# Will this change to a Trainium2 kernel pass its check?

The kernel runs 3 model parts in a row (unet, mamba780, pythia1b) on the 8 cores of one Trainium2 chip. It is written with Tile and Bass and kept as a source tree under src/, which a build step joins into one file. The check builds it, runs it in the instruction-level simulator with the race detector on, and compares the outputs with a reference. The source before the change passes.

## The change

~~~diff
--- a/src/mamba/ssd.py
+++ b/src/mamba/ssd.py
@@ -4,7 +4,7 @@
 from src.mamba import proj
 from src.mamba.config import ORDER
 LANE = {2: 3, 0: 4, 1: 2}
-INSIDE, BEFORE, DECAY, TURNED = (0, 5, 0), (3, None, 3), (None, (1, 2), (1, 2)), (4, 4, 7)
+INSIDE, BEFORE, DECAY, TURNED = (0, 5, 0), (3, None, 2), (None, (1, 2), (1, 2)), (4, 4, 3)
 def wide(col):
     return col.unsqueeze(2).to_broadcast([128, 6, 64])
 def heads(ap):
@@ -29,6 +29,17 @@
     g.tensor_tensor(heads(m["vdt"][:, b]), heads(m["vT"][:, b]), wide(m["dt"][:, b]), ALU.mult).then_inc(s.pool)
     proj.skip(kit, b, slice(0, 384), 0, 6)
     return n._replace(pool=n.pool + 2)
+def decays(kit, n, i):
+    s, b = kit.s, ORDER[i]
+    kit.nc.tensor.wait_ge(s.act, n.act)
+    kit.nc.tensor.wait_ge(s.dve, n.dve)
+    proj.decays(kit, DECAY[i], b)
+    kit.nc.scalar.wait_ge(s.dve, n.dve)
+    proj.fades(kit, n, b, (1, 2), DECAY[i])
+    return n._replace(pe=n.pe + 2, act=n.act + 6)
+def links(kit, n, i, act):
+    proj.links(kit, ORDER[i], i % 2, act - 6)
+    return n._replace(dve=n.dve + 6)
 def quadratic(kit, n, i, values_at, links_at):
     nc, m, s = kit.nc, kit.m, kit.s
     pe, b = nc.tensor, ORDER[i]
@@ -42,11 +53,12 @@
     mm.then_inc(s.pe)
     if b:
         pe.matmul(kit.ps[BEFORE[i]][:, 0:384], m["uS"][:, 4, 128 * b : 128 * b + 128], m["H"][:, b - 1], start=True, stop=True).then_inc(s.pe)
-def gated(kit, n, i, groups):
+    return n._replace(pe=n.pe + (2 if b else 1))
+def gated(kit, n, i, group):
     v, m, s = kit.nc.vector, kit.m, kit.s
     b = ORDER[i]
     inside = kit.ps[INSIDE[i]][:, 0:384]
-    v.wait_ge(s.pe, groups[-1])
+    v.wait_ge(s.pe, group)
     if b:
         v.tensor_tensor(heads(m["t1"]), heads(kit.ps[BEFORE[i]][:, 0:384]), wide(m["elr"][:, b]), ALU.mult).then_inc(s.dve)
         v.wait_ge(s.dve, n.dve + 1)
@@ -56,24 +68,13 @@
     else:
         v.tensor_tensor(m["yb"], inside, m["sz"][:, b], ALU.mult).then_inc(s.dve)
     return n._replace(dve=n.dve + (3 if b else 1))
-def chunk(kit, n, i, values_at):
+def turned(kit, n, i, gated_at):
     nc, m, s = kit.nc, kit.m, kit.s
     pe, v, g, b = nc.tensor, nc.vector, nc.gpsimd, ORDER[i]
-    if i:
-        pe.wait_ge(s.act, n.act)
-        pe.wait_ge(s.dve, n.dve)
-        proj.decays(kit, DECAY[i], b)
-        kit.nc.scalar.wait_ge(s.dve, n.dve)
-        proj.fades(kit, n, b, (1, 2), DECAY[i])
-        proj.links(kit, b, i % 2, n.act)
-        n = n._replace(pe=n.pe + 2, act=n.act + 6, dve=n.dve + 6)
-    quadratic(kit, n, i, values_at, n.dve)
-    groups = [n.pe + 1, n.pe + 2] if b else [n.pe + 1]
-    n = gated(kit, n, i, groups)._replace(pe=groups[-1])
     ys = m["ys"][:, i]
-    nc.scalar.wait_ge(s.dve, n.dve)
+    nc.scalar.wait_ge(s.dve, gated_at)
     nc.scalar.activation(m["t1"], m["yb"], ACT.Square, accum_out=ys[:, 384:386].bitcast(F32)).then_inc(s.act)
-    pe.wait_ge(s.dve, n.dve)
+    pe.wait_ge(s.dve, gated_at)
     ps = kit.psb(TURNED[i])
     for k in range(3):
         mm = pe.transpose(ps[:, 128 * k : 128 * k + 128], m["yb"][:, k::3], m["identb"])
@@ -87,4 +88,11 @@
     g.wait_ge(s.dve, n.dve + 3)
     exchange.send(kit, LANE[b], m[f"Y{b}"].bitcast(F32), ys[:, 0:386].bitcast(F32))
     return n._replace(pe=n.pe + 1, act=n.act + 1, dve=n.dve + 3, sent=n.sent + 16)
+def chunk(kit, n, i, values_at):
+    if i:
+        n = decays(kit, n, i)
+        n = links(kit, n, i, n.act)
+    n = quadratic(kit, n, i, values_at, n.dve)
+    n = gated(kit, n, i, n.pe)
+    return turned(kit, n, i, n.dve)
 
--- a/src/pythia/attn.py
+++ b/src/pythia/attn.py
@@ -58,10 +58,10 @@
         mm = pe.matmul(kit.ps[6][0:32, 256:257], m["prod"][:, e], m["onesf"][:, 0:1], start=e == 0, stop=e == 1)
     mm.then_inc(s.pe)
     return n._replace(pe=n.pe + 1)
-def turn(kit, n):
+def turn(kit, n, scored):
     nc, m, s = kit.nc, kit.m, kit.s
     v = nc.vector
-    v.wait_ge(s.pe, n.pe)
+    v.wait_ge(s.pe, scored)
     v.tensor_copy(m["s32"][:, FIRST:], kit.ps[5][:, FIRST:32]).then_inc(s.dve)
     nc.tensor.wait_ge(s.dve, n.dve + 1)
     nc.tensor.transpose(kit.ps[6][0:32, 0:128], m["s32"], m["identf"]).then_inc(s.pe)
@@ -72,7 +72,7 @@
 def softmax(kit, n):
     nc, m, s = kit.nc, kit.m, kit.s
     v, sx, p = nc.vector, m["sx"], m["pr"][:, 0:129]
-    v.wait_ge(s.dve, n.dve)
+    v.wait_ge(s.dve, n.dve - 1)
     v.tensor_reduce(sx[:, 0:1], m["sall"][:, 0:129], AX.X, ALU.max, negate=True).then_inc(s.dve)
     v.wait_ge(s.dve, n.dve + 1)
     v.tensor_scalar_mul(sx[:, 1:2], sx[:, 0:1], 0.0625).then_inc(s.dve)
--- a/src/pythia/block.py
+++ b/src/pythia/block.py
@@ -1,17 +1,26 @@
 from src.mamba import out, ssd
 from src.pythia import attn, ffn, final, norm
 def project(kit, n):
-    ready = n.dve + 24
-    n = norm.run(kit, n)
+    ready, decayed = n.dve + 24, []
+    def decays(kit, n):
+        decayed.append(ssd.decays(kit, n, 2))
+        return decayed[0]
+    n = norm.run(kit, n, decays)
+    n = ssd.links(kit, n, 2, decayed[0].act)
     n = attn.project(kit, n, ready)
     return ffn.up(kit, n, ready + 16), n
 def attend(kit, n, qkv, values):
     up = n
+    n = ssd.quadratic(kit, n, 2, values, qkv.dve)
+    inside = n.pe
     n = attn.combine(kit, n, qkv.act, qkv.dve)
     combined = n.dve
-    n = ssd.chunk(kit, n, 2, values)
+    n = ssd.gated(kit, n, 2, inside)
+    gated = n.dve
     n = attn.scores(kit, n, combined)
-    n = attn.turn(kit, n)
+    scored = n.pe
+    n = ssd.turned(kit, n, 2, gated)
+    n = attn.turn(kit, n, scored)
     n = ffn.hidden(kit, n, up.act, up.dve)
     hid = n.act - 1
     n = attn.softmax(kit, n)
@@ -19,8 +28,8 @@
     ffn.down(kit, hid)
     n = attn.weighted(kit, n)
     n = attn.values(kit, n, n.dve)
-    mixed = n.dve
+    n = ffn.attended(kit, n, n.dve)
+    n = final.send(kit, n)
     n = out.run(kit, n, 1, 0)
-    n = ffn.attended(kit, n, mixed)
-    return final.run(kit, n)
+    return final.finish(kit, n)
 
--- a/src/pythia/final.py
+++ b/src/pythia/final.py
@@ -1,12 +1,15 @@
 from src.common import exchange
 from src.common.kit import ALU
 from src.pythia.config import FIRST
-def run(kit, n):
-    nc, m, s = kit.nc, kit.m, kit.s
-    v, pe, g = nc.vector, nc.tensor, nc.gpsimd
+def send(kit, n):
+    g, m, s = kit.nc.gpsimd, kit.m, kit.s
     g.wait_ge(s.credit[0], 48)
     g.wait_ge(s.dve, n.dve)
     exchange.send(kit, 0, m["GP"], m["part"].rearrange("p c t -> p (c t)"))
+    return n._replace(sent=n.sent + 16)
+def finish(kit, n):
+    nc, m, s = kit.nc, kit.m, kit.s
+    v, pe = nc.vector, nc.tensor
     ps = kit.ps[5][:, 0:384].rearrange("p (c t) -> p c t", c=16)
     for lo, hi in ((0, 12), (12, 16)):
         pe.matmul(ps[:, lo:hi], m["identb"], m["xs"][:, lo % 12 : lo % 12 + hi - lo, FIRST:], start=lo == 0, stop=False)
@@ -25,5 +28,5 @@
     v.tensor_copy(m["orow"][:, 0:1024], kit.psb(6)[0:24]).then_inc(s.dve)
     nc.scalar.wait_ge(s.pe, n.pe + 3)
     nc.scalar.copy(m["orow"][:, 1024:2048], kit.psb(0)[0:24]).then_inc(s.act)
-    return n._replace(pe=n.pe + 3, act=n.act + 1, dve=n.dve + 2, sent=n.sent + 16)
+    return n._replace(pe=n.pe + 3, act=n.act + 1, dve=n.dve + 2)
 
--- a/src/pythia/norm.py
+++ b/src/pythia/norm.py
@@ -1,4 +1,5 @@
 from src.common import params
+from src.common import pe as pe_warm
 from src.common.kit import ALU
 from src.pythia.config import BA, BD, BM, BO, EPS, GA, GM
 from src.pythia.weights import PARAM_LOADS
@@ -14,7 +15,7 @@
     nc.vector.wait_ge(s.dve, n.dve + 1)
     nc.vector.tensor_tensor(m["bsum"], m["pp"][:, BO : BO + 16], m["pp"][:, BD : BD + 16], ALU.add).then_inc(s.dve)
     return n._replace(pe=n.pe + 1, dve=n.dve + 2)
-def run(kit, n):
+def run(kit, n, between):
     nc, m, s = kit.nc, kit.m, kit.s
     v, pe = nc.vector, nc.tensor
     x, st = m["Z2"].rearrange("p r c -> p (r c)")[R], m["lst"][R]
@@ -28,6 +29,7 @@
     mm.then_inc(s.pe)
     nc.scalar.wait_ge(s.pe, n.pe + 1)
     nc.scalar.copy(m["xs"], raw.rearrange("p (t k) -> p t k", k=32)).then_inc(s.act)
+    then = between(kit, n._replace(pe=n.pe + 1, act=n.act + 1))
     for i in range(3):
         v.bn_stats(st[:, 6 * i : 6 * i + 6], x[:, 512 * i : 512 * i + 512]).then_inc(s.dve)
     v.wait_ge(s.dve, n.dve + 1)
@@ -45,10 +47,11 @@
             pe.wait_ge(s.pool, n.pool + 1)
         else:
             pe.wait_ge(s.dve, n.dve + 5)
+        pe_warm.warm(kit, 5, 6)
         mm = pe.matmul(rows[:, i], st[:, col : col + 1].to_broadcast([32, 128]), m["identf"][R, R], start=True, stop=True)
     mm.then_inc(s.pe)
     v.wait_ge(s.act, n.act + 1)
-    v.wait_ge(s.pe, n.pe + 2)
+    v.wait_ge(s.pe, then.pe + 1)
     v.tensor_tensor(m["xh"], m["xs"], rows[:, 0:1].to_broadcast([128, 12, 32]), ALU.subtract).then_inc(s.dve)
     v.wait_ge(s.dve, n.dve + 7)
     v.tensor_tensor(m["xh"], m["xh"], rows[:, 1:2].to_broadcast([128, 12, 32]), ALU.mult).then_inc(s.dve)
@@ -57,5 +60,6 @@
         for t in range(16):
             g, b = (m["pp"][:, i + t : i + t + 1] for i in (gain, shift))
             v.tensor_scalar(m[name][:, t], m["xh"][:, t % 12], g, b, ALU.mult, ALU.add).then_inc(s.dve)
-    return n._replace(pe=n.pe + 2, act=n.act + 1, dve=n.dve + 40, pool=n.pool + 1)
+    pe_warm.warm(kit, 5, 8)
+    return then._replace(pe=then.pe + 1, dve=n.dve + 40, pool=n.pool + 1)
 
--- a/src/unet/weights.py
+++ b/src/unet/weights.py
@@ -1,16 +1,20 @@
 from concourse import bass
 from src.common import stream
 from src.unet.config import C1, C2, HEAD_PARAMS, PARAMS, ROWS, WK, WQ, WV, X
+def row(kit, name):
+    vec = kit.ins["unet_" + name]
+    return vec if len(vec.shape) == 2 else vec.unsqueeze(0)
 def begin(kit):
-    nc, m, ins, q = kit.nc, kit.m, kit.ins, kit.nc.scalar
-    stream.issue(kit, X, [(m["xo"], ins["unet_x"].rearrange("(b p) c -> p b c", p=128))])
-    row = lambda name: ins["unet_" + name] if len(ins["unet_" + name].shape) == 2 else ins["unet_" + name].unsqueeze(0)
+    m = kit.m
+    stream.issue(kit, X, [(m["xo"], kit.ins["unet_x"].rearrange("(b p) c -> p b c", p=128))])
     for i, name in enumerate(PARAMS):
-        q.dma_start(out=m["urow"][i : i + 1], in_=row(name)).then_inc(kit.s.par[0], 16)
+        kit.nc.scalar.dma_start(out=m["urow"][i : i + 1], in_=row(kit, name)).then_inc(kit.s.par[0], 16)
+def biases(kit):
+    q, m = kit.nc.sync, kit.m
     for name, dst, i in ROWS:
-        q.dma_start(out=m[dst][i : i + 1], in_=row(name)).then_inc(kit.s.par[1], 16)
+        q.dma_start(out=m[dst][i : i + 1], in_=row(kit, name)).then_inc(kit.s.par[1], 16)
     for i, name in enumerate(HEAD_PARAMS):
-        vec = ins["unet_" + name].rearrange("(t k) -> t k", k=128)
+        vec = kit.ins["unet_" + name].rearrange("(t k) -> t k", k=128)
         q.dma_start(out=m["hrow"][10 * i : 10 * i + 10], in_=vec).then_inc(kit.s.par[1], 16)
 def conv(kit, name, at):
     dst, loads = kit.m[name], []
@@ -22,6 +26,7 @@
 def convs(kit):
     begin(kit)
     conv(kit, "c1", C1)
+    biases(kit)
     for lane in range(3):
         stream.hold(kit, kit.s.recv[lane], 32)
     conv(kit, "c2", C2)
~~~

## Review

Nothing has been read yet beyond the diff, which reorders the Mamba chunk work inside the Pythia block, moves PSUM banks and shifts bias loads to another queue. Which files make up src/, so that the definitions behind these calls can be opened?

~~~text
$ wc -l src/*
    1 src/NAME
  206 src/build.py
   23 src/common/arena.py
   49 src/common/consts.py
   11 src/common/exchange.py
   36 src/common/groupnorm.py
   35 src/common/kit.py
    6 src/common/params.py
    4 src/common/pe.py
   13 src/common/stream.py
   10 src/main.py
   22 src/mamba/block.py
   14 src/mamba/config.py
   33 src/mamba/handover.py
   35 src/mamba/out.py
   62 src/mamba/plan.py
   67 src/mamba/prenorm.py
  209 src/mamba/proj.py
   89 src/mamba/ssd.py
   39 src/mamba/weights.py
  112 src/pythia/attn.py
   25 src/pythia/block.py
   21 src/pythia/cache.py
   20 src/pythia/config.py
   68 src/pythia/ffn.py
   28 src/pythia/final.py
   60 src/pythia/norm.py
   44 src/pythia/plan.py
   27 src/pythia/weights.py
   77 src/schedule.py
  170 src/unet/attn.py
   17 src/unet/config.py
  109 src/unet/conv.py
   75 src/unet/intake.py
   47 src/unet/output.py
   41 src/unet/plan.py
   43 src/unet/share.py
   43 src/unet/weights.py
 1991 total
~~~

The listing gave 38 files, about 1991 lines, with src/mamba/ssd.py at 89 lines and src/pythia/attn.py at 112. What does src/mamba/ssd.py hold before the change, including its PSUM bank tuples, waits and increments?

~~~text
$ cat -n src/mamba/ssd.py | sed -n '1,80p'
1	from src.common import exchange
2	from src.common.arena import F32
3	from src.common.kit import ACT, ALU
4	from src.mamba import proj
5	from src.mamba.config import ORDER
6	LANE = {2: 3, 0: 4, 1: 2}
7	INSIDE, BEFORE, DECAY, TURNED = (0, 5, 0), (3, None, 3), (None, (1, 2), (1, 2)), (4, 4, 7)
8	def wide(col):
9	    return col.unsqueeze(2).to_broadcast([128, 6, 64])
10	def heads(ap):
11	    return ap.rearrange("p (h e) -> p h e", h=6)
12	def states(kit, n):
13	    nc, m, s = kit.nc, kit.m, kit.s
14	    v = nc.vector
15	    nc.tensor.wait_ge(s.act, n.act)
16	    nc.tensor.wait_ge(s.dve, n.dve)
17	    for b in range(2):
18	        mm = nc.tensor.matmul(kit.ps[6 + b][:, 0:384], m["pn"][:, b], m["vde"][:, b], start=True, stop=True)
19	    mm.then_inc(s.pe)
20	    v.wait_ge(s.pe, n.pe + 1)
21	    v.tensor_tensor(heads(m["t1"]), heads(kit.ps[6][:, 0:384]), wide(m["ec"][:, 1]), ALU.mult).then_inc(s.dve)
22	    v.wait_ge(s.dve, n.dve + 1)
23	    v.tensor_tensor(m["H"][:, 1], m["t1"], kit.ps[7][:, 0:384], ALU.add).then_inc(s.dve)
24	    nc.scalar.wait_ge(s.dve, n.dve + 1)
25	    nc.scalar.copy(m["H"][:, 0], kit.ps[6][:, 0:384]).then_inc(s.act)
26	    return n._replace(pe=n.pe + 1, act=n.act + 1, dve=n.dve + 2)
27	def values(kit, n, b):
28	    g, m, s = kit.nc.gpsimd, kit.m, kit.s
29	    g.tensor_tensor(heads(m["vdt"][:, b]), heads(m["vT"][:, b]), wide(m["dt"][:, b]), ALU.mult).then_inc(s.pool)
30	    proj.skip(kit, b, slice(0, 384), 0, 6)
31	    return n._replace(pool=n.pool + 2)
32	def quadratic(kit, n, i, values_at, links_at):
33	    nc, m, s = kit.nc, kit.m, kit.s
34	    pe, b = nc.tensor, ORDER[i]
35	    inside = kit.ps[INSIDE[i]][:, 0:384]
36	    pe.wait_ge(s.pool, values_at)
37	    pe.wait_ge(s.dve, links_at)
38	    pe.matmul(inside, m["identb"], m["vs"][:, b], start=True, stop=False)
39	    for h in range(6):
40	        part = slice(64 * h, 64 * h + 64)
41	        mm = pe.matmul(inside[:, part], m["lk"][:, i % 2, h], m["vdt"][:, b, part], start=False, stop=h == 5)
42	    mm.then_inc(s.pe)
43	    if b:
44	        pe.matmul(kit.ps[BEFORE[i]][:, 0:384], m["uS"][:, 4, 128 * b : 128 * b + 128], m["H"][:, b - 1], start=True, stop=True).then_inc(s.pe)
45	def gated(kit, n, i, groups):
46	    v, m, s = kit.nc.vector, kit.m, kit.s
47	    b = ORDER[i]
48	    inside = kit.ps[INSIDE[i]][:, 0:384]
49	    v.wait_ge(s.pe, groups[-1])
50	    if b:
51	        v.tensor_tensor(heads(m["t1"]), heads(kit.ps[BEFORE[i]][:, 0:384]), wide(m["elr"][:, b]), ALU.mult).then_inc(s.dve)
52	        v.wait_ge(s.dve, n.dve + 1)
53	        v.tensor_tensor(m["t1"], m["t1"], inside, ALU.add).then_inc(s.dve)
54	        v.wait_ge(s.dve, n.dve + 2)
55	        v.tensor_tensor(m["yb"], m["t1"], m["sz"][:, b], ALU.mult).then_inc(s.dve)
56	    else:
57	        v.tensor_tensor(m["yb"], inside, m["sz"][:, b], ALU.mult).then_inc(s.dve)
58	    return n._replace(dve=n.dve + (3 if b else 1))
59	def chunk(kit, n, i, values_at):
60	    nc, m, s = kit.nc, kit.m, kit.s
61	    pe, v, g, b = nc.tensor, nc.vector, nc.gpsimd, ORDER[i]
62	    if i:
63	        pe.wait_ge(s.act, n.act)
64	        pe.wait_ge(s.dve, n.dve)
65	        proj.decays(kit, DECAY[i], b)
66	        kit.nc.scalar.wait_ge(s.dve, n.dve)
67	        proj.fades(kit, n, b, (1, 2), DECAY[i])
68	        proj.links(kit, b, i % 2, n.act)
69	        n = n._replace(pe=n.pe + 2, act=n.act + 6, dve=n.dve + 6)
70	    quadratic(kit, n, i, values_at, n.dve)
71	    groups = [n.pe + 1, n.pe + 2] if b else [n.pe + 1]
72	    n = gated(kit, n, i, groups)._replace(pe=groups[-1])
73	    ys = m["ys"][:, i]
74	    nc.scalar.wait_ge(s.dve, n.dve)
75	    nc.scalar.activation(m["t1"], m["yb"], ACT.Square, accum_out=ys[:, 384:386].bitcast(F32)).then_inc(s.act)
76	    pe.wait_ge(s.dve, n.dve)
77	    ps = kit.psb(TURNED[i])
78	    for k in range(3):
79	        mm = pe.transpose(ps[:, 128 * k : 128 * k + 128], m["yb"][:, k::3], m["identb"])
80	    mm.then_inc(s.pe)
~~~

The listing named src/pythia/attn.py, whose turn and softmax waits the diff edits. What do its lines show of the banks, semaphore waits and counts around combine, scores, turn and softmax?

~~~text
$ cat -n src/pythia/attn.py | sed -n '1,80p'
1	from src.common.kit import ACT, ALU, AX
2	from src.pythia.config import FIRST, QKV, V
3	from src.pythia.weights import PARAM_LOADS
4	def project(kit, n, ready):
5	    nc, m, s = kit.nc, kit.m, kit.s
6	    v, pe = nc.vector, nc.tensor
7	    halves = ((kit.ps[5], 0, 512), (kit.ps[6][:, 0:256], 512, 768))
8	    for load in range(QKV, QKV + 3):
9	        pe.wait_ge(s.ring[load % 8], 16 * (load // 8 + 1))
10	    pe.wait_ge(s.par[4], 16 * PARAM_LOADS)
11	    for t in range(16):
12	        pe.wait_ge(s.dve, ready - 15 + t)
13	        g = slice(32 * (t % 4), 32 * (t % 4) + 32)
14	        for ps, a, b in halves:
15	            pe.matmul(ps[g], m["hA"][:, t], m["pqkv"][:, t, a:b], start=t < 4, stop=t >= 12 and t % 4 != 0)
16	    for ps, a, b in halves:
17	        mm = pe.matmul(ps[0:32], m["ones"][0:1, 0:32], m["brow"][:, a:b], start=False, stop=True)
18	    mm.then_inc(s.pe)
19	    qk = kit.ps[5].rearrange("p (i e) -> p i e", i=2)
20	    lo, hi = qk[:, :, 0:32], qk[:, :, 32:64]
21	    cos, sin = (m["cs"][:, i : i + 1].to_broadcast([128, 2, 32]) for i in range(2))
22	    v.wait_ge(s.pe, n.pe + 1)
23	    for i, (a, b) in enumerate(((lo, cos), (hi, sin), (hi, cos), (lo, sin))):
24	        v.tensor_tensor(m["rt"][:, i], a, b, ALU.mult).then_inc(s.dve)
25	    v.tensor_copy(m["qkvp"][:, 0:2, 64:256], qk[:, :, 64:256]).then_inc(s.dve)
26	    v.wait_ge(s.dve, n.dve + 4)
27	    v.tensor_tensor(m["qkvp"][:, 0:2, 0:32], m["rt"][:, 0], m["rt"][:, 1], ALU.subtract).then_inc(s.dve)
28	    v.tensor_tensor(m["qkvp"][:, 0:2, 32:64], m["rt"][:, 2], m["rt"][:, 3], ALU.add).then_inc(s.dve)
29	    nc.scalar.wait_ge(s.pe, n.pe + 1)
30	    nc.scalar.copy(m["qkvp"][:, 2], kit.ps[6][:, 0:256]).then_inc(s.act)
31	    return n._replace(pe=n.pe + 1, act=n.act + 1, dve=n.dve + 7)
32	def combine(kit, n, act, dve):
33	    nc, m, s = kit.nc, kit.m, kit.s
34	    v = nc.vector
35	    flat, ps = m["qkvp"].rearrange("p k e -> p (k e)"), kit.ps[4][:, 0:192]
36	    nc.tensor.wait_ge(s.act, act)
37	    nc.tensor.wait_ge(s.dve, dve)
38	    for i in range(6):
39	        mm = nc.tensor.matmul(ps[:, 32 * i : 32 * i + 32], flat[:, 128 * i : 128 * i + 128], m["sel4b"], start=True, stop=True)
40	    mm.then_inc(s.pe)
41	    v.wait_ge(s.pe, n.pe + 1)
42	    v.tensor_copy(m["qT"], ps[:, 0:64].rearrange("p (e t) -> p e t", e=2)).then_inc(s.dve)
43	    v.tensor_copy(m["qkvT"].rearrange("p k t -> p (k t)"), ps).then_inc(s.dve)
44	    v.memset(m["s32"], 0.0).then_inc(s.dve)
45	    v.wait_ge(s.dve, n.dve + 2)
46	    v.tensor_tensor(m["prod"], m["qkvT"][:, 0:2], m["qkvT"][:, 2:4], ALU.mult).then_inc(s.dve)
47	    return n._replace(pe=n.pe + 1, dve=n.dve + 4)
48	def scores(kit, n, dve):
49	    nc, m, s = kit.nc, kit.m, kit.s
50	    pe, out = nc.tensor, kit.ps[5][:, 0:32]
51	    pe.wait_ge(s.dve, dve - 3)
52	    for b in range(24):
53	        t = FIRST + b
54	        for e in range(2):
55	            pe.matmul(out[:, t : t + 1], m["KT"][:, b, e], m["qT"][:, e, t : t + 1], start=e == 0, stop=e == 1)
56	    pe.wait_ge(s.dve, dve)
57	    for e in range(2):
58	        mm = pe.matmul(kit.ps[6][0:32, 256:257], m["prod"][:, e], m["onesf"][:, 0:1], start=e == 0, stop=e == 1)
59	    mm.then_inc(s.pe)
60	    return n._replace(pe=n.pe + 1)
61	def turn(kit, n):
62	    nc, m, s = kit.nc, kit.m, kit.s
63	    v = nc.vector
64	    v.wait_ge(s.pe, n.pe)
65	    v.tensor_copy(m["s32"][:, FIRST:], kit.ps[5][:, FIRST:32]).then_inc(s.dve)
66	    nc.tensor.wait_ge(s.dve, n.dve + 1)
67	    nc.tensor.transpose(kit.ps[6][0:32, 0:128], m["s32"], m["identf"]).then_inc(s.pe)
68	    v.wait_ge(s.pe, n.pe + 1)
69	    v.tensor_copy(m["sall"][:, 0:128], kit.ps[6][0:32, 0:128]).then_inc(s.dve)
70	    v.tensor_copy(m["sall"][:, 128:129], kit.ps[6][0:32, 256:257]).then_inc(s.dve)
71	    return n._replace(pe=n.pe + 1, dve=n.dve + 3)
72	def softmax(kit, n):
73	    nc, m, s = kit.nc, kit.m, kit.s
74	    v, sx, p = nc.vector, m["sx"], m["pr"][:, 0:129]
75	    v.wait_ge(s.dve, n.dve)
76	    v.tensor_reduce(sx[:, 0:1], m["sall"][:, 0:129], AX.X, ALU.max, negate=True).then_inc(s.dve)
77	    v.wait_ge(s.dve, n.dve + 1)
78	    v.tensor_scalar_mul(sx[:, 1:2], sx[:, 0:1], 0.0625).then_inc(s.dve)
79	    nc.scalar.wait_ge(s.dve, n.dve + 2)
80	    nc.scalar.activation(p, m["sall"][:, 0:129], ACT.Exp, bias=sx[:, 1:2], scale=0.0625, accum_out=sx[:, 2:3]).then_inc(s.act)
~~~

attn.py showed that softmax reads sall, which turn writes by its second and third Vector copies, and that the new wait is one count lower; scores uses banks 5 and 6, combine bank 4. What does src/pythia/ffn.py add to the Vector count in hidden, between turn and softmax, and which banks do up and down write?

~~~text
$ cat -n src/pythia/ffn.py | sed -n '1,68p'
1	from src.common.kit import ACT, ALU
2	from src.pythia.config import BU, DOWN, FIRST, OUT, UP
3	BANKS = (1, 2, 3, 7)
4	def up(kit, n, ready):
5	    nc, m, s = kit.nc, kit.m, kit.s
6	    pe = nc.tensor
7	    for load in range(UP, UP + 4):
8	        pe.wait_ge(s.ring[load % 8], 16 * (load // 8 + 1))
9	    for t in range(16):
10	        pe.wait_ge(s.dve, ready - 15 + t)
11	        g = slice(32 * (t % 4), 32 * (t % 4) + 32)
12	        for i in range(2):
13	            mm = pe.matmul(kit.ps[(3, 7)[i]][g], m["hM"][:, t], m["pup"][:, t, 512 * i : 512 * i + 512], start=t < 4, stop=t >= 12)
14	    mm.then_inc(s.pe)
15	    nc.vector.wait_ge(s.pe, n.pe + 1)
16	    nc.vector.tensor_copy(m["upS"][:, 0:512], kit.ps[3]).then_inc(s.dve)
17	    nc.scalar.wait_ge(s.pe, n.pe + 1)
18	    nc.scalar.copy(m["upS"][:, 512:1024], kit.ps[7]).then_inc(s.act)
19	    return n._replace(pe=n.pe + 1, act=n.act + 1, dve=n.dve + 1)
20	def hidden(kit, n, act, dve):
21	    nc, m, s = kit.nc, kit.m, kit.s
22	    ps = kit.ps[1][:, 0:256]
23	    nc.tensor.wait_ge(s.act, act)
24	    nc.tensor.wait_ge(s.dve, dve)
25	    for k in range(8):
26	        mm = nc.tensor.matmul(ps[:, 32 * k : 32 * k + 32], m["upS"][:, 128 * k : 128 * k + 128], m["sel4b"], start=True, stop=True)
27	    mm.then_inc(s.pe)
28	    bias = m["pp"][:, BU : BU + 8].unsqueeze(2).to_broadcast([128, 8, 32])
29	    nc.vector.wait_ge(s.pe, n.pe + 1)
30	    nc.vector.tensor_tensor(m["pre"], ps.rearrange("p (k t) -> p k t", k=8), bias, ALU.add).then_inc(s.dve)
31	    nc.scalar.wait_ge(s.dve, n.dve + 1)
32	    nc.scalar.activation(m["hid"], m["pre"], ACT.Gelu_apprx_tanh).then_inc(s.act)
33	    nc.scalar.activation(m["sx"][:, 4:5], m["mhalf"][0:32], ACT.Exp).then_inc(s.act)
34	    return n._replace(pe=n.pe + 1, act=n.act + 2, dve=n.dve + 1)
35	def product(kit, i, lhs, rhs, last):
36	    g = slice(32 * (i % 4), 32 * (i % 4) + 32)
37	    for k, bank in enumerate(BANKS):
38	        mm = kit.nc.tensor.matmul(kit.ps[bank][g], lhs, rhs[:, 512 * k : 512 * k + 512], start=i < 4, stop=last)
39	    return mm
40	def down(kit, act):
41	    pe, m, s = kit.nc.tensor, kit.m, kit.s
42	    for load in range(DOWN, DOWN + 4):
43	        pe.wait_ge(s.ring[load % 8], 16 * (load // 8 + 1))
44	    pe.wait_ge(s.act, act)
45	    rows = [m[name][:, k] for name, count in (("pdA", 2), ("pdB", 1), ("pdC", 2), ("pdD", 3)) for k in range(count)]
46	    for k in range(8):
47	        product(kit, k, m["hid"][:, k], rows[k], k in (6, 7))
48	def attended(kit, n, dve):
49	    nc, m, s = kit.nc, kit.m, kit.s
50	    pe = nc.tensor
51	    pe.wait_ge(s.ring[OUT % 8], 16 * (OUT // 8 + 1))
52	    pe.wait_ge(s.dve, dve)
53	    for e in range(2):
54	        mm = product(kit, 8 + e, m["mixT"][:, e], m["pwo"][:, e], True)
55	    mm.then_inc(s.pe)
56	    for k, bank in enumerate(BANKS):
57	        out = m["dsb"][:, 512 * k : 512 * k + 512]
58	        engine = (nc.vector, nc.scalar)[k % 2]
59	        engine.wait_ge(s.pe, n.pe + 1)
60	        (nc.scalar.copy(out, kit.ps[bank]).then_inc(s.act) if k % 2 else nc.vector.tensor_copy(out, kit.ps[bank]).then_inc(s.dve))
61	    for c in range(16):
62	        if c % 4 == 0:
63	            pe.wait_ge(*((s.act, n.act + c // 8 + 1) if c // 4 % 2 else (s.dve, n.dve + c // 8 + 1)))
64	        mm = pe.matmul(kit.ps[4][:, 32 * c : 32 * c + 32], m["dsb"][:, 128 * c : 128 * c + 128], m["sel4b"], start=True, stop=True)
65	    mm.then_inc(s.pe)
66	    nc.vector.wait_ge(s.pe, n.pe + 2)
67	    nc.vector.tensor_copy(m["part"], kit.ps[4].rearrange("p (c t) -> p c t", c=16)[:, :, FIRST:]).then_inc(s.dve)
68	    return n._replace(pe=n.pe + 2, act=n.act + 2, dve=n.dve + 3)
~~~

ffn.py answered that hidden adds one Vector count at line 30, after turn, and that down writes banks 1, 2, 3 and 7 while up writes 3 and 7. Hazards so far: bank 2 and 3 sharing, Activation counts of fades, bank 5 under warming, queue order of biases. Where in proj.py are decays, fades and links set, and which waits lie between them?

~~~text
$ grep -rnE '^def |^[A-Z]|kit\.ps|wait_ge' src/mamba/proj.py
5:PE_END, ACT_END, DVE_END, POOL_END = 22, 26, 32, 3
6:Z_PE, Z_ACT, Z_DVE = {2: 4, 0: 6, 1: 8}, {2: 3, 0: 5, 1: 6}, {2: 2, 0: 4, 1: 5}
7:Z_BANK = {2: 2, 0: 3, 1: 4}
8:def weights(kit, first):
10:        kit.nc.tensor.wait_ge(kit.s.ring[load % 8], 16 * (load // 8 + 1))
11:def tile(kit, bank, w, lo, xg_at=None):
15:            nc.tensor.wait_ge(s.dve, xg_at + t)
16:        mm = nc.tensor.matmul(kit.ps[bank][:, 0:384], w[:, t, lo : lo + 128], m["xg"][:, t], start=t == 0, stop=t == 11)
18:def gate(kit, b):
21:        mm = nc.tensor.matmul(kit.ps[Z_BANK[b]][:, 0:390], m["xg"][:, t, 128 * b : 128 * b + 128], m["mz"][:, t, 0:390], start=t == 0, stop=t == 11)
23:def conv(kit, bank, k):
26:        mm = nc.tensor.matmul(kit.ps[bank][:, 0:384], m["dg"][:, 4 * k + j], m["up"][:, k, j : j + 384], start=j == 0, stop=j == 3)
28:def turn(kit, bank, k, chunks):
31:        mm = nc.tensor.transpose(kit.psb(bank)[:, 128 * i : 128 * i + 128], m["uS"][:, k, 128 * b : 128 * b + 128], m["identb"])
33:def decays(kit, banks, b):
37:            ps = kit.ps[bank][:, 128 * h : 128 * h + 128]
43:def run_pe(kit, n, xg_at):
46:    act, dve = (lambda k: pe.wait_ge(s.act, n.act + k)), (lambda k: pe.wait_ge(s.dve, n.dve + k))
67:        mm = pe.matmul(kit.ps[7][:, part], m["uS"][:, 3, part], m["uS"][:, 4, part], start=True, stop=True)
73:    pe.matmul(kit.ps[6][:, 0:18], m["tri"], flat, start=True, stop=True)
74:    pe.matmul(kit.ps[6][:, 32:50], m["onesf"][:, 0:1].to_broadcast([128, 128]), flat, start=True, stop=True).then_inc(s.pe)
93:def run_act(kit, n):
96:    pe, dve = (lambda k: a.wait_ge(s.pe, n.pe + k)), (lambda k: a.wait_ge(s.dve, n.dve + k))
99:        a.activation(m["uS"][:, k], kit.ps[bank][:, 0:384], ACT.Silu).then_inc(s.act)
102:        a.activation(m["sz"][:, b], kit.ps[Z_BANK[b]][:, 0:384], ACT.Silu, scale=m["rst"][:, b : b + 1]).then_inc(s.act)
105:        a.copy(m["vT"][:, :, 128 * k : 128 * k + 128], kit.psb(bank)[:, 0:384].rearrange("p (b c) -> p b c", b=3)).then_inc(s.act)
113:    a.wait_ge(s.act, n.act + 7)
115:    a.wait_ge(s.act, n.act + 8)
118:    a.copy(m["gT"].rearrange("p b t -> p (b t)"), kit.ps[7][:, 0:384]).then_inc(s.act)
120:    a.copy(m["pn"].rearrange("p b c -> p (b c)"), kit.psb(5)[:, 0:256]).then_inc(s.act)
123:    a.activation(flat("ec"), kit.ps[6][:, 32:50], ACT.Exp).then_inc(s.act)
133:def fades(kit, n, b, groups, banks):
136:        a.wait_ge(s.pe, n.pe + groups[i])
139:            a.activation(m["fd"][:, 3 * i + h], kit.ps[banks[i]][:, 128 * h : 128 * h + 128], ACT.Exp, bias=bias).then_inc(s.act)
140:def links(kit, b, slot, act):
143:        v.wait_ge(s.act, act + 1 + h)
145:def run_dve(kit, n):
148:    pe, act = (lambda k: v.wait_ge(s.pe, n.pe + k)), (lambda k: v.wait_ge(s.act, n.act + k))
151:        v.tensor_tensor(m["up"][:, k, 3:387], kit.ps[bank][:, 0:384], m["rbc"], ALU.mult).then_inc(s.dve)
154:        v.scalar_tensor_tensor(m["dx"][:, b], kit.ps[Z_BANK[b]][:, 384:390], m["rst"][:, b : b + 1], m["dtb"], ALU.mult, ALU.add).then_inc(s.dve)
(55 lines in all)
~~~

The search placed decays at line 33, fades at 133 and links at 140 of proj.py, with fades exponentiating PSUM banks into fd on the scalar engine after waits from n.pe, and links waiting per head from act plus one. How does src/pythia/norm.py run, where decays is now inserted, use its banks, counts and tiles?

~~~text
$ cat -n src/pythia/norm.py | sed -n '1,60p'
1	from src.common import params
2	from src.common.kit import ALU
3	from src.pythia.config import BA, BD, BM, BO, EPS, GA, GM
4	from src.pythia.weights import PARAM_LOADS
5	R = slice(96, 128)
6	def setup(kit, n, bank):
7	    nc, m, s = kit.nc, kit.m, kit.s
8	    nc.tensor.wait_ge(s.par[4], 16 * PARAM_LOADS)
9	    nc.tensor.wait_ge(s.dve, n.dve)
10	    nc.tensor.wait_ge(s.act, n.act)
11	    params.turn(kit, m["prows"][0:104], kit.psb(bank)[:, 0:104]).then_inc(s.pe)
12	    nc.vector.wait_ge(s.pe, n.pe + 1)
13	    nc.vector.tensor_copy(m["pp"][:, 0:104], kit.psb(bank)[:, 0:104]).then_inc(s.dve)
14	    nc.vector.wait_ge(s.dve, n.dve + 1)
15	    nc.vector.tensor_tensor(m["bsum"], m["pp"][:, BO : BO + 16], m["pp"][:, BD : BD + 16], ALU.add).then_inc(s.dve)
16	    return n._replace(pe=n.pe + 1, dve=n.dve + 2)
17	def run(kit, n):
18	    nc, m, s = kit.nc, kit.m, kit.s
19	    v, pe = nc.vector, nc.tensor
20	    x, st = m["Z2"].rearrange("p r c -> p (r c)")[R], m["lst"][R]
21	    for engine in (v, pe):
22	        engine.wait_ge(s.recv[5], 64)
23	    raw = kit.psb(3)[:, 0:384]
24	    pe.wait_ge(s.dve, n.dve)
25	    pe.wait_ge(s.act, n.act)
26	    for t in range(12):
27	        mm = pe.transpose(raw[:, 32 * t : 32 * t + 32], x[:, 128 * t : 128 * t + 128], m["identb"][R, R])
28	    mm.then_inc(s.pe)
29	    nc.scalar.wait_ge(s.pe, n.pe + 1)
30	    nc.scalar.copy(m["xs"], raw.rearrange("p (t k) -> p t k", k=32)).then_inc(s.act)
31	    for i in range(3):
32	        v.bn_stats(st[:, 6 * i : 6 * i + 6], x[:, 512 * i : 512 * i + 512]).then_inc(s.dve)
33	    v.wait_ge(s.dve, n.dve + 1)
34	    v.tensor_copy(st[:, 18:24], st[:, 0:6]).then_inc(s.dve)
35	    v.wait_ge(s.dve, n.dve + 4)
36	    v.bn_aggr(st[:, 24:26], st[:, 0:24]).then_inc(s.dve)
37	    v.wait_ge(s.dve, n.dve + 5)
38	    v.tensor_scalar_add(st[:, 26:27], st[:, 25:26], EPS).then_inc(s.dve)
39	    nc.gpsimd.wait_ge(s.pool, n.pool)
40	    nc.gpsimd.wait_ge(s.dve, n.dve + 6)
41	    nc.gpsimd.tensor_tensor(st[:, 27:28], st[:, 26:27], m["mhalf"][R], ALU.pow).then_inc(s.pool)
42	    rows = kit.ps[4][:, 0:64].rearrange("p (i k) -> p i k", i=2)
43	    for i, col in enumerate((24, 27)):
44	        if i:
45	            pe.wait_ge(s.pool, n.pool + 1)
46	        else:
47	            pe.wait_ge(s.dve, n.dve + 5)
48	        mm = pe.matmul(rows[:, i], st[:, col : col + 1].to_broadcast([32, 128]), m["identf"][R, R], start=True, stop=True)
49	    mm.then_inc(s.pe)
50	    v.wait_ge(s.act, n.act + 1)
51	    v.wait_ge(s.pe, n.pe + 2)
52	    v.tensor_tensor(m["xh"], m["xs"], rows[:, 0:1].to_broadcast([128, 12, 32]), ALU.subtract).then_inc(s.dve)
53	    v.wait_ge(s.dve, n.dve + 7)
54	    v.tensor_tensor(m["xh"], m["xh"], rows[:, 1:2].to_broadcast([128, 12, 32]), ALU.mult).then_inc(s.dve)
55	    v.wait_ge(s.dve, n.dve + 8)
56	    for name, gain, shift in (("hA", GA, BA), ("hM", GM, BM)):
57	        for t in range(16):
58	            g, b = (m["pp"][:, i + t : i + t + 1] for i in (gain, shift))
59	            v.tensor_scalar(m[name][:, t], m["xh"][:, t % 12], g, b, ALU.mult, ALU.add).then_inc(s.dve)
60	    return n._replace(pe=n.pe + 2, act=n.act + 1, dve=n.dve + 40, pool=n.pool + 1)
~~~

norm.py showed the raw transposes in bank 3, which the scalar engine copies to xs, the statistics rows in bank 4, and Vector reading xs and bank 4 after an Activation and a Tensor count, of which the insertion raises the Tensor one by two. What does pe_warm.warm in src/common/pe.py read and write, and does it increment a semaphore?

~~~text
$ cat -n src/common/pe.py | sed -n '1,4p'
1	def warm(kit, bank, count):
2	    rhs = kit.m["identb"].unsqueeze(1).to_broadcast([128, 4, 128])
3	    for _ in range(count):
4	        kit.nc.tensor.matmul(kit.ps[bank], kit.m["ones"], rhs, start=True, stop=True)
~~~

pe.py answered that warm reads identb and ones and writes the whole given bank without an increment. Which calls fill src/mamba/block.py, and what last counts does it hand on?

~~~text
$ cat -n src/mamba/block.py | sed -n '1,22p'
1	from src.common import exchange
2	from src.mamba import handover, out, prenorm, proj, ssd
3	def project(kit, n):
4	    xg_at = n.dve + 2
5	    n = prenorm.run(kit, n)
6	    return proj.run(kit, n, xg_at)
7	def scan(kit, n):
8	    m, s, g = kit.m, kit.s, kit.nc.gpsimd
9	    n = ssd.states(kit, n)
10	    n = ssd.chunk(kit, n, 0, n.pool)
11	    n = ssd.values(kit, n, 0)
12	    first = n.pool
13	    n = handover.block(kit, n, 2, (1, 2))
14	    n = ssd.chunk(kit, n, 1, first)
15	    n = out.run(kit, n, 2, 7)
16	    n = ssd.values(kit, n, 1)
17	    for b in (0, 1, 3):
18	        n = handover.block(kit, n, b, (1, 2))
19	    g.wait_ge(s.act, n.act)
20	    exchange.grant(kit, 3, [m["Z0"], m["Z1"]])
21	    exchange.grant(kit, 0, [m["GP"]])
22	    return n
~~~

block.py gave the scan order, ending with handover blocks and two exchange.grant calls, with the arguments 3 and 0. Counts handed to norm come from the end of scan, where handover.block runs. Which engines, banks, waits and counts does src/mamba/handover.py use?

~~~text
$ cat -n src/mamba/handover.py | sed -n '1,33p'
1	from concourse import bass
2	from src.mamba.config import COLS
3	def block(kit, n, b, banks):
4	    nc, m, s = kit.nc, kit.m, kit.s
5	    a, g = nc.scalar, nc.gpsimd
6	    y = m["y0n"][:, b, 0:1280].rearrange("p (r x) -> p r x", x=160)
7	    nc.tensor.wait_ge(s.act, n.act)
8	    nc.tensor.wait_ge(s.dve, n.dve)
9	    if b == 3:
10	        nc.tensor.wait_ge(s.recv[6], 48)
11	    for half in range(2):
12	        for k in range(5):
13	            out = kit.psb(banks[half])[:, 128 * k : 128 * k + 128]
14	            mm = nc.tensor.transpose(out, m["G0"][:, 5 * half + k, 128 * b : 128 * b + 128], m["identb"])
15	        mm.then_inc(s.pe)
16	    first, second = (kit.psb(i)[:, 0:640].rearrange("p (t k) -> p t k", k=128) for i in banks)
17	    a.wait_ge(s.pe, n.pe + 1)
18	    a.copy(y[:, 0:5, 0:128], first).then_inc(s.act)
19	    a.wait_ge(s.pe, n.pe + 2)
20	    a.copy(y[:, 5:8, 0:128], second[:, 0:3]).then_inc(s.act)
21	    for i in range(2):
22	        a.copy(y[:, :, 128 + 16 * i : 144 + 16 * i], second[:, 3 + i].rearrange("p (r k) -> p r k", r=8)).then_inc(s.act)
23	    n = n._replace(pe=n.pe + 2, act=n.act + 4)
24	    if b == 3:
25	        return n
26	    g.wait_ge(s.act, n.act)
27	    g.tensor_copy(m["y0n"][:, b, 1280:1536], m["y0n"][:, b, 0:256]).then_inc(s.pool)
28	    g.wait_ge(s.pool, n.pool + 1)
29	    g.tensor_copy(m["xres"][:, b], m["y0n"][:, b, bass.ds(kit.core["gpsimd"] * COLS, COLS)]).then_inc(s.pool)
30	    return n._replace(pool=n.pool + 2)
31	def store(kit):
32	    out = kit.outs[0].rearrange("(b p) c -> p b c", p=128)
33	    kit.nc.sync.dma_start(out=out, in_=kit.m["y0n"][:, :, 0:1280])
~~~

block.py and handover.py showed that GP is granted at the end of scan, and that handover uses banks 1 and 2 read by scalar copies. What does the tail of ssd.chunk wait for before its Y send, and which banks and tiles does it read?

~~~text
$ cat -n src/mamba/ssd.py | sed -n '72,89p'
72	    n = gated(kit, n, i, groups)._replace(pe=groups[-1])
73	    ys = m["ys"][:, i]
74	    nc.scalar.wait_ge(s.dve, n.dve)
75	    nc.scalar.activation(m["t1"], m["yb"], ACT.Square, accum_out=ys[:, 384:386].bitcast(F32)).then_inc(s.act)
76	    pe.wait_ge(s.dve, n.dve)
77	    ps = kit.psb(TURNED[i])
78	    for k in range(3):
79	        mm = pe.transpose(ps[:, 128 * k : 128 * k + 128], m["yb"][:, k::3], m["identb"])
80	    mm.then_inc(s.pe)
81	    v.wait_ge(s.pe, n.pe + 1)
82	    for k in range(3):
83	        part = slice(128 * k, 128 * k + 128)
84	        v.tensor_scalar_mul(ys[:, part], ps[:, part], m["gob"][:, k : k + 1]).then_inc(s.dve)
85	    g.wait_ge(s.credit[1], 32)
86	    g.wait_ge(s.act, n.act + 1)
87	    g.wait_ge(s.dve, n.dve + 3)
88	    exchange.send(kit, LANE[b], m[f"Y{b}"].bitcast(F32), ys[:, 0:386].bitcast(F32))
89	    return n._replace(pe=n.pe + 1, act=n.act + 1, dve=n.dve + 3, sent=n.sent + 16)
~~~

The bias loads remain: who waits on or increments par[1], and who names urow, hrow and the destinations of ROWS?

~~~text
$ grep -rnE 'par\[|urow|hrow|brow|ROWS|hbias|HEAD_PARAMS|PARAM_LOADS' src
src/main.py:9:    kit = Kit(tc, ins, outs, schedule.ROWS)
src/mamba/config.py:12:GA, TV, TP, PARAM_ROWS = 0, 12, 24, 32
src/mamba/plan.py:6:ROWS = [
src/mamba/weights.py:24:PARAM_LOADS = 6 + 2 + 4
src/mamba/weights.py:39:        nc.scalar.dma_start(out=dst, in_=src).then_inc(kit.s.par[2], 16)
src/mamba/prenorm.py:3:from src.mamba.config import EPS, GA, PARAM_ROWS, TP, TV
src/mamba/prenorm.py:4:from src.mamba.weights import PARAM_LOADS
src/mamba/prenorm.py:8:    nc.tensor.wait_ge(s.par[2], 16 * PARAM_LOADS)
src/mamba/prenorm.py:11:    params.turn(kit, m["mrows"][0:PARAM_ROWS], kit.psb(7)[:, 0:PARAM_ROWS]).then_inc(s.pe)
src/mamba/prenorm.py:12:    nc.scalar.wait_ge(s.par[2], 16 * PARAM_LOADS)
src/mamba/prenorm.py:19:    v.tensor_copy(m["pm"][:, 0:PARAM_ROWS], kit.psb(7)[:, 0:PARAM_ROWS]).then_inc(s.dve)
src/mamba/prenorm.py:35:        a.dma_start(out=m["dup"][96 + 16 * i : 112 + 16 * i], in_=x[0:16, 8 + i]).then_inc(s.par[3], 16)
src/mamba/prenorm.py:41:            v.wait_ge(s.par[3], 32)
src/pythia/norm.py:4:from src.pythia.weights import PARAM_LOADS
src/pythia/norm.py:8:    nc.tensor.wait_ge(s.par[4], 16 * PARAM_LOADS)
src/pythia/attn.py:3:from src.pythia.weights import PARAM_LOADS
src/pythia/attn.py:10:    pe.wait_ge(s.par[4], 16 * PARAM_LOADS)
src/pythia/attn.py:17:        mm = pe.matmul(ps[0:32], m["ones"][0:1, 0:32], m["brow"][:, a:b], start=False, stop=True)
src/pythia/plan.py:4:ROWS = [
src/pythia/plan.py:16:    ("brow", C + 256, (1, 768), BF16, U_IN, P_QKV),
src/pythia/weights.py:17:PARAM_LOADS = len(PARAMS) + 5
src/pythia/weights.py:20:    q, sem, at = nc.scalar, kit.s.par[4], 0
src/pythia/weights.py:25:        q.dma_start(out=m["brow"][:, 256 * i : 256 * i + 256], in_=ins["pythia1b_b_" + name].unsqueeze(0)).then_inc(sem, 16)
src/schedule.py:14:ROWS = [*consts.ROWS, *unet_plan.ROWS, *mamba_plan.ROWS, *pythia_plan.ROWS]
src/common/consts.py:4:ROWS = [
src/unet/intake.py:5:from src.unet.config import B1, EPS, G1, HEAD_PARAMS, PARAMS, X
src/unet/intake.py:35:    nc.tensor.wait_ge(s.par[0], 16 * k)
src/unet/intake.py:36:    params.turn(kit, m["urow"][:, 0:128], kit.psb(7)[:, 0:k])
src/unet/intake.py:37:    params.turn(kit, m["urow"][:, 128:160], kit.psb(7)[0:32, k : 2 * k]).then_inc(s.pe)
src/unet/intake.py:46:    g, core, k = nc.gpsimd, kit.core["gpsimd"], 10 * len(HEAD_PARAMS)
src/unet/intake.py:47:    nc.tensor.wait_ge(s.par[1], 112)
src/unet/intake.py:49:    params.turn(kit, m["hrow"], kit.psb(7)[:, 0:k]).then_inc(s.pe)
src/unet/config.py:5:ROWS = (("b_c1c", "crow1", 0), ("time", "crow1", 1), ("b_c2c", "crow2", 0), ("b_o", "urow_o", 0))
src/unet/config.py:14:HEAD_PARAMS = ("b_q", "b_k", "b_v")
src/unet/output.py:18:    conv.bias(kit, mine, m["urow_o"], slice(0, 128), 512, start=True, stop=False)
src/unet/output.py:23:    conv.bias(kit, other, m["urow_o"], slice(128, 160), 512, start=False, stop=False)
src/unet/plan.py:4:ROWS = [
src/unet/plan.py:21:    ("urow", E + 7008, (6, 160), BF16, U_IN, U_IN),
src/unet/plan.py:24:    ("urow_o", E + 7968, (1, 160), BF16, U_IN, U_O),
src/unet/plan.py:25:    ("hrow", E + 8288, (30, 128), BF16, U_IN, U_IN),
(47 lines in all)
~~~

The search showed four rows and three heads for par[1], and a Tensor wait for 112 at intake.py line 47. Row readers in the convolution are the last open side of the bias move. Do lines 45 to 75 of src/unet/conv.py put every row read after a par[1] wait?

~~~text
$ cat -n src/unet/conv.py | sed -n '7,75p'
7	def taps(t):
8	    return [8 * j + t if t < 8 else 16 + 2 * j + t for j in range(3)]
9	def bias(kit, out, row, cols, width, **flags):
10	    ones = kit.m["ones"][0 : row.shape[0], 0:1].to_broadcast([row.shape[0], width])
11	    return kit.nc.tensor.matmul(out, row[:, cols], ones, **flags)
12	def part(kit, w, row, ps, lo, hi, tiles, residual, silu=None):
13	    nc, m, s = kit.nc, kit.m, kit.s
14	    if tiles[0] == 0:
15	        if silu is not None:
16	            nc.tensor.wait_ge(s.act, silu + 1)
17	        bias(kit, ps, row, slice(0, 128), hi - lo, start=True, stop=False)
18	    for t in tiles:
19	        if silu is not None:
20	            nc.tensor.wait_ge(s.act, silu + share.chunk(t))
21	        for j, slot in enumerate(taps(t)):
22	            stop = t == 9 and j == 2 and not residual
23	            mm = nc.tensor.matmul(ps, w[:, slot, 0:128], m["hp"][:, t, 1 + lo + j : 1 + hi + j], start=False, stop=stop)
24	    if residual and tiles[-1] == 9:
25	        for b in range(lo // 128, (hi + 127) // 128):
26	            a, z = max(lo, 128 * b), min(hi, 128 * b + 128)
27	            mm = nc.tensor.matmul(ps[:, a - lo : z - lo], m["xo"][:, b, 0:128], m["identb"][:, a % 128 : a % 128 + z - a], start=False, stop=z == hi)
28	    return mm
29	def rest(kit, w, ps, silu):
30	    nc, m, s = kit.nc, kit.m, kit.s
31	    i = 0
32	    for t in range(10):
33	        nc.tensor.wait_ge(s.act, silu + share.chunk(t))
34	        for j, slot in enumerate(taps(t)):
35	            g = slice(32 * (i % 4), 32 * (i % 4) + 32)
36	            mm = nc.tensor.matmul(ps[g], w[:, slot, 128:160], m["hp"][:, t, 1 + j : 513 + j], start=i < 4, stop=i >= 26)
37	            i += 1
38	    mm.then_inc(s.pe)
39	def total(kit, row, out, residual):
40	    nc, m, s = kit.nc, kit.m, kit.s
41	    nc.tensor.matmul(out, m["sel4"], m["rp"], start=True, stop=False)
42	    for b in range(4 if residual else 0):
43	        nc.tensor.matmul(out[:, 128 * b : 128 * b + 128], m["xo"][:, b, 128:160], m["identb"], start=False, stop=False)
44	    bias(kit, out, row, slice(128, 160), 512, start=False, stop=True).then_inc(s.pe)
45	def run(kit, n, rnd, name, load, residual):
46	    nc, m, s = kit.nc, kit.m, kit.s
47	    v, pe, a, g = nc.vector, nc.tensor, nc.scalar, nc.gpsimd
48	    w, row = m[name], m[name.replace("c", "crow")]
49	    (_, cut), _ = share.parts(rnd)
50	    banks = [kit.ps[i] for i in BANKS[rnd - 1]]
51	    p0, p1, rem = banks[0][:, 0:cut], banks[2][:, 0 : 512 - cut], banks[3][0:32]
52	    pe.wait_ge(s.par[1], 112)
53	    for i in range(6):
54	        pe.wait_ge(s.ring[(load + i) % 8], 16 * ((load + i) // 8 + 1))
55	    part(kit, w, row, p0, 0, cut, range(10), residual, n.act - 8).then_inc(s.pe)
56	    rest(kit, w, banks[1], n.act - 4)
57	    part(kit, w, row, p1, cut, 512, range(4), residual)
58	    pe.wait_ge(s.dve, n.dve + 3)
59	    total(kit, row, rem, residual)
60	    part(kit, w, row, p1, cut, 512, range(4, 10), residual).then_inc(s.pe)
61	    pe_warm.warm(kit, IDLE[rnd - 1], 4)
62	    v.wait_ge(s.sent, n.sent)
63	    v.wait_ge(s.pe, n.pe + 1)
64	    v.tensor_copy(m["hs"][:, 0:cut], p0).then_inc(s.dve)
65	    v.bn_stats(m["bn"][:, 0, 0:6], p0).then_inc(s.dve)
66	    v.wait_ge(s.pe, n.pe + 2)
67	    v.tensor_copy(m["rp"], banks[1]).then_inc(s.dve)
68	    v.wait_ge(s.pe, n.pe + 3)
69	    v.tensor_copy(m["hr"], rem).then_inc(s.dve)
70	    v.bn_stats(m["bn"][0:32, 1, 0:6], rem).then_inc(s.dve)
71	    at = groupnorm.moments(kit, n._replace(dve=n.dve + 5), 1, 1).dve
72	    g.wait_ge(s.credit[0], 16 * rnd)
73	    g.wait_ge(s.dve, n.dve + 1)
74	    share.main(kit, rnd, 0)
75	    g.wait_ge(s.dve, n.dve + 4)
~~~

conv.py line 52 holds Tensor for par[1] before the row reads in run; block.py in the diff keeps softmax after hidden. Does the changed kernel pass the check?

## Verdict

1. The change starts chunk 2's decay work inside norm, puts its links after norm, spreads the rest over attend, sends part before out.run for b=1, and queues biases on sync.
2. Counts: rows arrive at n.pe+1+2+1, which then.pe+1 expects; links waits from decayed act-6; scored and gated_at are saved before turned and turn add counts. No shift was found.
3. Banks: decays waits on n.act+1, past the handover copies from banks 1 and 2. BEFORE reuses bank 2 after qkv.dve, which includes links and so fades. turned enters bank 3 after gated_at, past the upS copy; down follows through hid, whose pre follows turned's copies. Warm writes bank 5 after norm's dve and act waits, before project starts it again.
4. softmax drops one count: hidden's pre (ffn.py 30) is that count, and sall's copies stay covered.
5. Early send: GP is granted after the last G0 transposes; turned's Y send precedes it.
6. Biases: seven increments make 112; conv.py 52 and intake.py 47 wait for it, and the loads precede the recv holds.
7. Weightiest is bank 3, shared by raw, up, turned and down: closed. Expected: passes.

Forecast: passes.

## The check

~~~text
tile_stack_unet_mamba780_pythia1b.py: 36 modules, 1851 lines
Relative error of output 0 in the simulator: 3.719e-03
Relative error of output 1 in the simulator: 5.310e-03
Relative error of output 2 in the simulator: 6.141e-03
1 passed
~~~

## What the pass rests on

The check passed, as the verdict expected. The most exposed new count is then.pe + 1 in norm.py, since the old n.pe + 2 is now reached by the first decays bank while rows sits in bank 4. How does src/common/kit.py make ps and psb: one tensor per bank under two views, or two tensors?

~~~text
$ cat -n src/common/kit.py | sed -n '1,35p'
1	from typing import NamedTuple
2	from concourse import mybir
3	from src.common import arena
4	ACT = mybir.ActivationFunctionType
5	ALU = mybir.AluOpType
6	AX = mybir.AxisListType
7	RING = 8
8	LANES = 8
9	class N(NamedTuple):
10	    pe: int = 0
11	    act: int = 0
12	    dve: int = 0
13	    pool: int = 0
14	    sent: int = 0
15	class Sems:
16	    def __init__(self, tc):
17	        self.pe, self.act, self.dve, self.pool = (tc.alloc_semaphore(f"{n}_at") for n in ("pe", "act", "dve", "pool"))
18	        self.par = [tc.alloc_semaphore(f"par{i}") for i in range(5)]
19	        self.ring = [tc.alloc_semaphore(f"ring{i}") for i in range(RING)]
20	        self.sent, self.gone, self.settled = (tc.alloc_semaphore(n) for n in ("sent", "gone", "settled"))
21	        self.recv = [tc.alloc_semaphore(f"recv{i}", fresh=True) for i in range(LANES)]
22	        self.credit = [tc.alloc_semaphore(f"credit{i}", fresh=True) for i in range(4)]
23	def whole(tensor):
24	    return tensor[tuple(slice(None) for _ in tensor.shape)]
25	class Kit:
26	    def __init__(self, tc, ins, outs, rows):
27	        self.tc, self.nc = tc, tc.nc
28	        self.ins = {k: whole(v) for k, v in ins.items()}
29	        self.outs = [whole(o) for o in outs]
30	        self.m = arena.place(tc.nc, rows)
31	        self.ps = arena.banks(tc.nc)
32	        self.s = Sems(tc)
33	        self.core = {}
34	    def psb(self, bank):
35	        return self.ps[bank].bitcast(arena.BF16)
~~~

kit.py lines 34 and 35 answered that psb is a bitcast of ps; norm.py takes rows from ps itself, and a read of bank 4 likely does not fail for its tensor's name. Does Vector reading rows on the old count meet the race detector, a read check, or a pass?

In norm.py, then.pe + 1 makes Vector wait for the last rows matmul in bank 4. It equals n.pe + 4: one increment for the transposes, two for decays, one for rows. With n.pe + 2 the first decays bank already meets the wait, and nothing else orders the subtraction and multiplication into xh after the two rows matmuls, which stand behind warming on Tensor. Vector should read bank 4 while Tensor has yet to write it: a data race.

~~~diff
--- a/src/pythia/norm.py
+++ b/src/pythia/norm.py
@@ -51,7 +51,7 @@
         mm = pe.matmul(rows[:, i], st[:, col : col + 1].to_broadcast([32, 128]), m["identf"][R, R], start=True, stop=True)
     mm.then_inc(s.pe)
     v.wait_ge(s.act, n.act + 1)
-    v.wait_ge(s.pe, then.pe + 1)
+    v.wait_ge(s.pe, n.pe + 2)
     v.tensor_tensor(m["xh"], m["xs"], rows[:, 0:1].to_broadcast([128, 12, 32]), ALU.subtract).then_inc(s.dve)
     v.wait_ge(s.dve, n.dve + 7)
     v.tensor_tensor(m["xh"], m["xh"], rows[:, 1:2].to_broadcast([128, 12, 32]), ALU.mult).then_inc(s.dve)
~~~

Data race: the race detector likely reports a RaceCondition in PSUM bank 4 between a rows matmul on Tensor and Vector's read for xh in norm.py. The build should still accept the kernel.

~~~text
tile_stack_unet_mamba780_pythia1b.py: 36 modules, 1851 lines
E   concourse.bass_interp.WorkerRaceCondition: Worker process crashed during simulation: 2 (exit code 1), 3 (exit code 1), 4 (exit code 1), 6 (exit code 1), 7 (exit code 1)
E   Worker 2 raised bass_rust.PsumBankConflict: PSUM bank conflict (core 1): PE WRITE(bank4) and the earlier DVE READ(bank4) both use PSUM bank 4, partitions 0-31, and nothing orders them: the earlier instruction is DVE instruction #264 and engine PE is only synchronized with DVE instructions through #261. Two engines may not access one 2048-byte PSUM bank within the same 32-partition quadrant at the same time, reads included and whether or not their bytes overlap (here partitions 0-127 on DVE and 0-127 on PE): the bank is one single-ported RAM per partition and the hardware does not arbitrate. On trn2 the NEFF runs to completion and NRT reports TRAINIUM_NC_ERROR_TYPE_PSUM_COLLISION (NRT_EXEC_COMPLETED_WITH_ERR, code 1004), a colliding read can return corrupted data and a colliding Activation or DVE write is mostly dropped; measured for every pairing of a PE write, an Activation read or write and a DVE read or write in one block, clean across quadrants and across banks. Order the two with a semaphore wait, or put them on different banks. (neuron-cc's scheduler fences such pairs, in a
E   Prior Instruction I-2313 : DVE TensorTensor wait:S[dve_at]>=263 out=[dt.float32@timed_kernel/xh_211_set:[[384, 128], [1, 384]]] in=[dt.float32@timed_kernel/xh_211_set:[[384, 128], [1, 384]], dt.float32@bank4_set+32:[[512, 128], [0, 12], [1, 32]]] op=AluOpType.mult  update:S[dve_at]++1 layer=timed_kernel
E   Current Instruction I-2300 :  PE Matmult out=[dt.float32@bank4_set:[[512, 128], [1, 32]]] in=[dt.float32@timed_kernel/identf_94_set+12384:[[128, 32], [1, 32]], dt.float32@timed_kernel/lst_215_set+3096:[[32, 32], [0, 128]]] start_tensor_calc=True stop_tensor_calc=True tile_size=(32, 128) tile_position=(96, 0)  layer=timed_kernel
E   Prior READ AP: PhysicalAccessPattern(ap=[[512, 128], [0, 12], [1, 32]], offset=32, dtype=dt.float32, dynamic_ap_info=None, memref='bank4', memsetref='bank4_set', shape_register=None, bass_ap=None)
E   Current WRITE AP: PhysicalAccessPattern(ap=[[512, 128], [1, 32]], offset=0, dtype=dt.float32, dynamic_ap_info=None, memref='bank4', memsetref='bank4_set', shape_register=None, bass_ap=None)
E   Prior Instruction Traceback:
E     File "test_sim_stack_unet_mamba780_pythia1b.py", line 1161, in test_tile_stack_unet_mamba780_pythia1b
E       _rtest()
E     File "test_sim_stack_unet_mamba780_pythia1b.py", line 867, in test_tile_stack_unet_mamba780_pythia1b
E       _ret = tile_stack_unet_mamba780_pythia1b_kernel(tc, ins, outs)
E     File "src/main.py:10, in tile_stack_unet_mamba780_pythia1b_kernel
E       schedule__run(kit)
E     File "src/schedule.py:64, in schedule__run
E       n, qkv = pythia_block__project(kit, n)
E     File "src/pythia/block.py:8, in pythia_block__project
E       n = pythia_norm__run(kit, n, decays)
E     File "src/pythia/norm.py:57, in pythia_norm__run
E       v.tensor_tensor(m["xh"], m["xh"], rows[:, 1:2].to_broadcast([128, 12, 32]), common_kit__ALU.mult).then_inc(s.dve)
E   Current Instruction Traceback:
E     File "test_sim_stack_unet_mamba780_pythia1b.py", line 1161, in test_tile_stack_unet_mamba780_pythia1b
E       _rtest()
E     File "test_sim_stack_unet_mamba780_pythia1b.py", line 867, in test_tile_stack_unet_mamba780_pythia1b
E       _ret = tile_stack_unet_mamba780_pythia1b_kernel(tc, ins, outs)
E     File "src/main.py:10, in tile_stack_unet_mamba780_pythia1b_kernel
E       schedule__run(kit)
E     File "src/schedule.py:64, in schedule__run
E       n, qkv = pythia_block__project(kit, n)
E     File "src/pythia/block.py:8, in pythia_block__project
E       n = pythia_norm__run(kit, n, decays)
E     File "src/pythia/norm.py:51, in pythia_norm__run
E       mm = pe.matmul(rows[:, i], st[:, col : col + 1].to_broadcast([32, 128]), m["identf"][pythia_norm__R, pythia_norm__R], start=True, stop=True)
E   (The other workers' errors are in this exception's `raised`, and on stderr.)
1 failed
~~~

## Why

In src/pythia/norm.py the inserted decays adds two increments of semaphore pe between the transposes and the rows matmuls, so the rows increment is n.pe + 4. Vector's wait on then.pe + 1 equals that count, so its reads of bank 4 for xh follow rows. With n.pe + 2, which the first decays bank reaches, the run failed on bank 4. That run isolates this wait alone; the other bank, queue and count choices were not tried separately.

The try's forecast slipped on the kind of failure: it named RaceCondition, but worker 2 raised PsumBankConflict, between Vector's earlier read at offset 32 and the rows write at offset 0, ranges that do not overlap.

In these runs, the kernel passed where Vector's wait on pe counted through the rows increment, and failed where an earlier increment met it.

Read before the verdict: src/mamba/ssd.py:1-80, src/pythia/attn.py:1-80, src/pythia/ffn.py:1-68, src/pythia/norm.py:1-60, src/common/pe.py:1-4, src/mamba/block.py:1-22, src/mamba/handover.py:1-33, src/mamba/ssd.py:72-89, src/unet/conv.py:7-75.
